# Will this change to a Trainium2 kernel pass its check?

The kernel runs 3 model parts in a row (pe, gru, lumina) on the 8 cores of one Trainium2 chip. It is written with Tile and Bass and kept as a source tree under src/, which a build step joins into one file. The check builds it, runs it in the instruction-level simulator with the race detector on, and compares the outputs with a reference. The source before the change passes.

## The change

~~~diff
--- a/src/common/sems.py
+++ b/src/common/sems.py
@@ -34,8 +34,8 @@
                     bank.append(Sem(tc, f"{engine}_{i}"))
                 assert not hasattr(self, name), name
                 setattr(self, name, bank[i].rebase())
-def close(nc, a, s, done, engines, early=(), dram=(), most=None, late=()):
-    named = [n for _, names in early for n in names]
+def close(nc, a, s, done, engines, early=(), dram=(), most=None, late=(), but=()):
+    named = [n for _, names in early for n in names] + list(but)
     for sem, names in early:
         done[(sem.sem, sem.n)] = a.whole(*names)
     if most:
--- a/src/lumina/mlp.py
+++ b/src/lumina/mlp.py
@@ -8,10 +8,11 @@
 def wires(tc):
     left = tc.alloc_semaphore("hid_left")
     return [Wire(tc, f"hid{m}", left) for m in CHUNKS]
-def hidden(nc, a, t, s, stream, tk, k):
+def hidden(nc, a, t, s, stream, tk, rows, k):
     if k == 0:
         for ticket in tk["lw_gu"]:
             stream.need(nc.tensor, ticket)
+        rows.need(nc.tensor)
     m, u = k // 2, k % 2
     s.sg.wait(nc.tensor, k - 1)
     s.hd.wait(nc.tensor, k - 1)
--- a/src/lumina/proj.py
+++ b/src/lumina/proj.py
@@ -5,9 +5,10 @@
     for odd in range(2):
         last = nc.vector.tensor_copy(t["lrb"][64 * odd : 64 * odd + 64, :, :], t["lrecv"][64:128, odd::2, 1, :])
     s.rb.up(last)
-def project(nc, a, t, s, stream, tk):
+def project(nc, a, t, s, stream, tk, heads):
     for ticket in tk["lw_o"]:
         stream.need(nc.tensor, ticket)
+    heads.need(nc.tensor)
     for i in range(12):
         if i == 8:
             s.rb.wait(nc.tensor, 1)
--- a/src/lumina/sections.py
+++ b/src/lumina/sections.py
@@ -48,28 +48,18 @@
             qkv.store_values(nc, a, t, s, u)
         attention.divide(nc, a, t, s)
         close(nc, a, s, done, "dve act pe", [(s.sd, ["lsend"])], [every])
-def early_rows(tc, a, t, k, stream, tk):
+def project(tc, a, t, k, ins, stream, tk, heads, rows, x):
     nc = tc.nc
-    s = Sems(tc, "le", own="yp fin", pe="pe")
-    done = {}
-    a.used.clear()
-    with tc.tile_critical(name="gru_early_rows", done=done):
-        gru_out.early(nc, a, t, k, s, stream, tk)
-        gru_out.store_early(nc, a, t, s)
-        s.pe.wait(nc.sync, 1)
-        close(nc, a, s, done, "act pe", [(s.yp, ["gyp"])])
-def project(tc, a, t, k, ins, stream, tk, heads):
-    nc = tc.nc
-    s = Sems(tc, "lo", own="ho xs fin", pe="pj fm mp px", act="rl rp mr", dve="rb m4 xt xm st fi fo hs hr m1 pr")
+    s = Sems(tc, "lo", own="ho xs yp fin", pe="pj fm mp px pe", act="rl rp mr", dve="rb m4 xt xm st fi fo hs hr m1 pr")
     done = {}
     a.used.clear()
     with tc.tile_critical(name="lumina_projection", done=done):
         tk["lw_down"] = [load.mlp_down(nc, t, ins, stream, 0)]
-        heads.need(nc.vector, nc.tensor)
+        heads.need(nc.vector)
         proj.pair_up(nc, t, s)
         s.m1.up(nc.vector.memset(t["lone"][:, :], 1.0))
         proj.permutation(nc, t, k, s)
-        proj.project(nc, a, t, s, stream, tk)
+        proj.project(nc, a, t, s, stream, tk, heads)
         proj.add(nc, a, t, s, stream, tk)
         ln.stats(nc, t, s, t["lxm"][:, :])
         ln.mix(nc, a, t, k, s, 2)
@@ -79,18 +69,26 @@
         ln.turn(nc, s, t["lh2_own"][:, :, :], t["lh2"][:, :])
         proj.deal(nc, a, t, s)
         mod.spread_own(nc, a, t, s)
-        warm(nc, a, t, 14, 5)
-        close(nc, a, s, done, "dve pe act", [(s.ho, ["lh2_own"]), (s.xs, ["lxs"])])
+        s.ho.wait(nc.gpsimd, 1)
+        rows.put(nc, t["lh2_all"][:, :, :, :], t["lh2_own"][:, :, :], repeat="R p q i -> S p R q i")
+        s.xs.wait(nc.gpsimd, 1)
+        x.put(nc, t["lx_all"][:, :], t["lxs"][:, :], rearrange="R (S i) f -> S (R i) f")
+        gru_out.early(nc, a, t, k, s, stream, tk)
+        gru_out.store_early(nc, a, t, s)
+        warm(nc, a, t, 6, 5)
+        for wire, names in ((rows, ["lh2_own", "lh2_all"]), (x, ["lxs", "lx_all"])):
+            done[(wire.left, wire.n)] = a.whole(*names)
+        close(nc, a, s, done, "dve pe act", [(s.yp, ["gyp"])], but=["lh2_own", "lh2_all", "lxs", "lx_all"])
 def last(tc, a, t, k, ins, stream, tk, rows, chunks, x):
     nc = tc.nc
     s = Sems(tc, "lm", own="hd y0 y1 fin", pe="pg pd", act="sg", dve="yt")
     done = {}
     a.used.clear()
     with tc.tile_critical(name="lumina_mlp", done=done):
-        rows.need(nc.tensor, nc.sync)
+        rows.need(nc.sync)
         tk["lw_down"].append(load.mlp_down(nc, t, ins, stream, 1))
         for i in mlp.STEPS:
-            mlp.hidden(nc, a, t, s, stream, tk, i)
+            mlp.hidden(nc, a, t, s, stream, tk, rows, i)
             mlp.silu(nc, a, t, s, i)
             mlp.multiply(nc, a, t, s, i)
         for m in mlp.CHUNKS:
--- a/src/schedule.py
+++ b/src/schedule.py
@@ -64,14 +64,10 @@
         tc.no_sync_barrier()
         heads.send(tc, (t["lrecv"][:, :, :, :], t["lsend"][:, :, :, :]), rearrange="R p S n i -> S p R n i")
         tc.no_sync_barrier()
-        sections.early_rows(tc, a, t, k, stream, tk)
         for buf in (y0_g, y0_e):
             pe_out.store(nc, buf, outs[0], pid == 0)
         tc.no_sync_barrier()
-        sections.project(tc, a, t, k, ins, stream, tk, heads)
-        tc.no_sync_barrier()
-        rows2.send(tc, (t["lh2_all"][:, :, :, :], t["lh2_own"][:, :, :]), repeat="R p q i -> S p R q i")
-        x.send(tc, (t["lx_all"][:, :], t["lxs"][:, :]), rearrange="R (S i) f -> S (R i) f")
+        sections.project(tc, a, t, k, ins, stream, tk, heads, rows2, x)
         tc.no_sync_barrier()
         first.send(2, gru_out.sends(t, y1), [y1[:, :]])
     tc.no_sync_barrier()
~~~

## Review

The diff calls rows.put, x.put, wire.left and wire.n inside a critical section where send stood before. This look asks where put, send and need are defined or used in src/.

~~~text
$ grep -rnE 'Wire\(|class Wire|def put|def send|def need|\.put\(|\.send\(|\.need\(|rows2|\bgyp\b|def early|def store_early' src
src/pe/proj.py:9:        stream.need(nc.vector, ticket)
src/pe/proj.py:14:    stream.need(nc.tensor, tk["row"]["ls_a"])
src/pe/proj.py:21:        stream.need(nc.vector, ticket)
src/pe/mlp.py:13:            stream.need(pe, ticket)
src/pe/mlp.py:28:        stream.need(nc.tensor, tk["w_down"][m // 4])
src/pe/mlp.py:55:        stream.need(nc.tensor, ticket)
src/pe/ln_m.py:11:        stream.need(nc.tensor, ticket)
src/pe/ln_a.py:8:        stream.need(nc.tensor, ticket)
src/pe/ln_a.py:19:        stream.need(pe, ticket)
src/pe/ln_a.py:38:        stream.need(eng, ticket)
src/pe/ln_a.py:46:    stream.need(nc.vector, tk["x", i])
src/pe/qkv.py:21:    stream.need(nc.gpsimd, tk["cs"][x])
src/pe/out.py:5:def send_g(t, buf):
src/pe/out.py:8:def send_e(t, buf):
src/gru/drive.py:15:            stream.need(pe, ticket)
src/gru/drive.py:34:        stream.need(pe, ticket)
src/gru/drive.py:42:        stream.need(nc.vector, ticket)
src/gru/recur.py:14:                stream.need(pe, tk["w_back"][q // 2])
src/gru/plan.py:26:    "gyp": ("D", 61440, (64, 768), BF),
src/gru/out.py:8:def early(nc, a, t, k, s, stream, tk):
src/gru/out.py:11:        stream.need(pe, ticket)
src/gru/out.py:19:def store_early(nc, a, t, s):
src/gru/out.py:22:        s.yp.up(nc.scalar.copy(t["gyp"][:, at : at + w], half(a, n)))
src/gru/out.py:25:        stream.need(nc.tensor, ticket)
src/gru/out.py:47:        stream.need(v, ticket)
src/gru/out.py:55:def sends(t, buf):
src/gru/out.py:57:    out = [(lambda rank: rows[rank, 0:4], t["gyp"][:, :])]
src/schedule.py:34:    rows, heads, rows2, x = (exchange.Wire(tc, n) for n in ("rows", "heads", "rows2", "x"))
src/schedule.py:55:        first.send(0, pe_out.send_g(t, y0_g), [y0_g[:, :]], QUIET)
src/schedule.py:57:        rows.send(tc, (t["hn_all"][:, :, :, :], t["hn_own"][:, :, :]), repeat="R p q i -> S p R q i")
src/schedule.py:59:        first.send(1, pe_out.send_e(t, y0_e), [y0_e[:, :]])
src/schedule.py:65:        heads.send(tc, (t["lrecv"][:, :, :, :], t["lsend"][:, :, :, :]), rearrange="R p S n i -> S p R n i")
src/schedule.py:73:        rows2.send(tc, (t["lh2_all"][:, :, :, :], t["lh2_own"][:, :, :]), repeat="R p q i -> S p R q i")
src/schedule.py:74:        x.send(tc, (t["lx_all"][:, :], t["lxs"][:, :]), rearrange="R (S i) f -> S (R i) f")
src/schedule.py:76:        first.send(2, gru_out.sends(t, y1), [y1[:, :]])
src/schedule.py:78:    l_out.send(tc, t, lambda: sections.last(tc, a, t, k, ins, stream, tk, rows2, chunks, x))
src/common/first.py:15:    def send(self, i, sends, wholes, lanes=0xFFFF):
src/common/stream.py:20:    def need(self, engine, ticket):
src/common/consts.py:31:    def early(self, nc):
src/common/exchange.py:16:class Wire:
(73 lines in all)
~~~

The list shows Wire at src/common/exchange.py:16 and sends at src/schedule.py:57, 65, 73 and 74; it printed no definition of put. This look asks what Wire.put, send and need increment and wait for, and which engine starts the exchange.

~~~text
$ cat -n src/common/exchange.py | sed -n '1,80p'
1	ALL = [list(range(8))]
2	def nothing():
3	    return None
4	def scatter(tc, pairs, pattern="R p S f -> S p R f", body=nothing):
5	    with tc.collective(replica_groups=ALL, shared_outs=[r for r, _ in pairs], sems=len(pairs)) as cc:
6	        made = body()
7	        for (recv, send), sem in zip(pairs, cc.sems):
8	            n = cc.remote_dma_broadcast_einops(recv, send, remote_sem=sem, rearrange=pattern)
9	            cc.wait_inc(sem, n, acquire=[recv])
10	    return made
11	def gather(tc, recv, send, pattern="R p f -> S p R f", hold=False, body=nothing):
12	    with tc.collective(replica_groups=ALL, shared_outs=[recv], sems=1) as cc:
13	        body()
14	        n = cc.remote_dma_broadcast_einops(recv, send, remote_sem=cc.sems[0], repeat=pattern)
15	        return cc.wait_inc(cc.sems[0], n, acquire=[recv], block_collective=hold)
16	class Wire:
17	    def __init__(self, tc, name, left=None):
18	        self.name, self.n = name, 0
19	        self.came, self.left = tc.alloc_semaphore(f"{name}_came"), left or tc.alloc_semaphore(f"{name}_left")
20	    def put(self, nc, recv, send, **pattern):
21	        nc.gpsimd.remote_dma_broadcast_einops(recv, send, remote_sem=self.came, local_sem=self.left, **pattern)
22	        self.n += 16
23	    def send(self, tc, *pairs, **pattern):
24	        done = {}
25	        with tc.tile_critical(name=f"send_{self.name}", done=done):
26	            for recv, send in pairs:
27	                self.put(tc.nc, recv, send, **pattern)
28	            done[(self.left, self.n)] = list({x.tensor.name: x.tensor.ap() for pair in pairs for x in pair}.values())
29	    def need(self, *engines):
30	        for engine in engines:
31	            engine.wait_ge(self.came, self.n)
~~~

Wire.put starts the broadcast on gpsimd, came counts arrivals, left counts departures, and each put adds 16 to n; send maps left to recv and send tensors. Next question: what does close in src/common/sems.py, edited in the diff, put into done, and what do up and wait of Sem compare?

~~~text
$ cat -n src/common/sems.py | sed -n '1,70p'
1	ENGINES = {"pe": "tensor", "act": "scalar", "dve": "vector", "pool": "gpsimd"}
2	class Sem:
3	    def __init__(self, tc, name):
4	        self.sem = tc.alloc_semaphore(name)
5	        self.n = self.base = 0
6	        self.seen = {}
7	    def rebase(self):
8	        self.base = self.n
9	        return self
10	    def count(self):
11	        return self.n - self.base
12	    def up(self, inst, by=1):
13	        inst.then_inc(self.sem, by)
14	        self.n += by
15	        return self.count()
16	    def wait(self, engine, value):
17	        key = str(engine.engine)
18	        value += self.base
19	        if value > self.base and value > self.seen.get(key, 0):
20	            engine.wait_ge(self.sem, value)
21	            self.seen[key] = value
22	class Sems:
23	    banks = {}
24	    @classmethod
25	    def start(cls):
26	        cls.banks.clear()
27	    def __init__(self, tc, section, own="", **by_engine):
28	        for name in own.split():
29	            setattr(self, name, Sem(tc, f"{section}_{name}"))
30	        for engine, names in by_engine.items():
31	            bank = self.banks.setdefault(engine, [])
32	            for i, name in enumerate(names.split()):
33	                if i == len(bank):
34	                    bank.append(Sem(tc, f"{engine}_{i}"))
35	                assert not hasattr(self, name), name
36	                setattr(self, name, bank[i].rebase())
37	def close(nc, a, s, done, engines, early=(), dram=(), most=None, late=()):
38	    named = [n for _, names in early for n in names]
39	    for sem, names in early:
40	        done[(sem.sem, sem.n)] = a.whole(*names)
41	    if most:
42	        done[(most.sem, most.n)] = a.touched(*named, *late)
43	    for e in engines.split():
44	        s.fin.up(getattr(nc, ENGINES[e]).drain(fusable=True))
45	    done[(s.fin.sem, s.fin.n)] = (a.whole(*late) if most else a.touched(*named)) + list(dram)
~~~

The diff moves gru_out.early and gru_out.store_early, which the first listing put at src/gru/out.py:8 and 19, behind the projection. This look asks which PSUM offsets and semaphores they use and what they wait for before writing.

~~~text
$ cat -n src/gru/out.py | sed -n '1,62p'
1	from concourse import mybir
2	from src.common.arena import BF
3	from src.gru import config as c
4	ALU = mybir.AluOpType
5	HALVES = ((0, 512), (512, 256))
6	def half(a, n):
7	    return a.bank(7, HALVES[n][1], rows=slice(64 * n, 64 * n + 64))
8	def early(nc, a, t, k, s, stream, tk):
9	    pe = nc.tensor
10	    for ticket in tk["gb_o"]:
11	        stream.need(pe, ticket)
12	    for n, (at, w) in enumerate(HALVES):
13	        pe.matmul(half(a, n), lhsT=k.ident[0:64, 0:64], rhs=t["y_g"][0:64, at : at + w], start=True, stop=False, skip_group_check=True)
14	        pe.matmul(half(a, n), lhsT=t["ones"][0:1, 0:64], rhs=t["gb_o"][:, at : at + w], start=False, stop=False, skip_group_check=True)
15	    for q in range(c.K):
16	        for n, (at, w) in enumerate(HALVES):
17	            last = pe.matmul(half(a, n), lhsT=t["gst"][:, q, 0:64], rhs=t["gw_o"][:, q, at : at + w], start=False, stop=q == c.K - 1, skip_group_check=True)
18	    s.pe.up(last)
19	def store_early(nc, a, t, s):
20	    s.pe.wait(nc.scalar, 1)
21	    for n, (at, w) in enumerate(HALVES):
22	        s.yp.up(nc.scalar.copy(t["gyp"][:, at : at + w], half(a, n)))
23	def last(nc, a, t, s, stream, tk):
24	    for ticket in tk["gw_o"]:
25	        stream.need(nc.tensor, ticket)
26	    s.r.wait(nc.tensor, c.STEPS)
27	    for q in range(c.K):
28	        s.hm.wait(nc.tensor, 2 * c.STEPS + 1 + q // 3)
29	        for g in range(c.FOLD):
30	            last = nc.tensor.matmul(a.bank(0, c.W, rows=slice(32 * g, 32 * g + 32)), lhsT=t["gst"][:, q, 64:96], rhs=t["gw_o"][:, q, c.W * g : c.W * g + c.W], start=q == 0, stop=q == c.K - 1, skip_group_check=True)
31	    s.pl.up(last)
32	def unfold(nc, a, t, s):
33	    s.yl.wait(nc.tensor, 1)
34	    for half in range(2):
35	        last = nc.tensor.matmul(a.bank(3, c.W, at=c.W * half), lhsT=t["gpick"][:, half, :], rhs=t["gy4"][:, :], start=True, stop=True, skip_group_check=True)
36	    s.pu.up(last)
37	def picks(nc, t, k, s):
38	    for half in range(2):
39	        pick = k.ident.rearrange("p (j b i) -> p j b i", j=2, b=2)[:, :, half, :]
40	        s.se.up(nc.vector.tensor_copy(t["gpick"][:, half, :].rearrange("p (d j i) -> p d j i", d=2, j=2), pick.unsqueeze(1).broadcast_to([128, 2, 2, 32])))
41	def store_unfolded(nc, a, t, s):
42	    s.pu.wait(nc.scalar, 1)
43	    s.yu.up(nc.scalar.copy(t["gyl"][:, :], a.bank(3, 2 * c.W)))
44	def residual(nc, t, s, stream, tk):
45	    v = nc.vector
46	    for ticket in tk["gb4"] + tk["gx4"]:
47	        stream.need(v, ticket)
48	    s.rs.up(v.tensor_tensor(out=t["gx4"][:, :], in0=t["gx4"][:, :], in1=t["gb4"][:, :], op=ALU.add))
49	def add_last(nc, a, t, s):
50	    s.pl.wait(nc.vector, 1)
51	    s.rs.wait(nc.vector, 1)
52	    s.yl.up(nc.vector.tensor_tensor(out=t["gy4"][:, :], in0=a.bank(0, c.W), in1=t["gx4"][:, :], op=ALU.add))
53	def buffer(nc):
54	    return nc.dram_tensor("y1_all", [c.STEPS * 128, c.D], BF)
55	def sends(t, buf):
56	    rows = buf[:, :].rearrange("(t r i) f -> r t i f", t=c.STEPS, r=8)
57	    out = [(lambda rank: rows[rank, 0:4], t["gyp"][:, :])]
58	    for g in range(2):
59	        cols = slice(2 * c.W * g, 2 * c.W * g + 2 * c.W)
60	        out.append((lambda rank, cols=cols: rows[rank, 4:6, :, cols], t["gyl"][32 * g : 32 * g + 32, :]))
61	    return out
~~~

close drains the named engines into fin and excludes early names and the new but names; out.py:7 uses bank 7, lines 13 to 17 read y_g, ones, gb_o, gst, gw_o, and line 22 writes gyp. This look asks where those tiles lie in src/gru/plan.py.

~~~text
$ cat -n src/gru/plan.py | sed -n '1,60p'
1	from src.common.arena import BF, F32
2	PLAN = {
3	    "w_in": ("B", 0, (128, 6, 2304), BF),
4	    "w_back": ("B", 27648, (128, 6, 2304), BF),
5	    "gw_o": ("B", 55296, (128, 6, 768), BF),
6	    "gy4": ("D", 27136, (128, 192), BF),
7	    "gb4": ("D", 27904, (128, 192), BF),
8	    "gxT": ("D", 38656, (128, 8, 96), BF),
9	    "gsel": ("D", 40192, (97, 6, 32), BF),
10	    "gdrz": ("D", 55296, (97, 1536), BF),
11	    "gdn": ("D", 25600, (97, 768), BF),
12	    "gh": ("D", 40960, (128, 192), F32),
13	    "gh0": ("D", 41728, (128, 192), BF),
14	    "gon": ("D", 42112, (128, 192), F32),
15	    "gst": ("D", 43008, (128, 6, 112), BF),
16	    "gst0": ("D", 44352, (128, 6, 32), BF),
17	    "ghb": ("D", 44736, (128, 192), BF),
18	    "gr": ("D", 45312, (128, 192), F32),
19	    "gz": ("D", 46080, (128, 192), F32),
20	    "gt": ("D", 49152, (128, 192), F32),
21	    "gn": ("D", 49920, (128, 192), F32),
22	    "gx4": ("D", 50688, (128, 192), BF),
23	    "gb_o": ("D", 51200, (1, 768), BF),
24	    "gpick": ("D", 52736, (128, 2, 128), BF),
25	    "gzh": ("D", 58368, (128, 192), F32),
26	    "gyp": ("D", 61440, (64, 768), BF),
27	    "gyl": ("D", 14336, (128, 384), BF),
28	}
~~~

The diff edits proj.project in src/lumina/proj.py, and bank 7 of out.py:7 may be shared. This look asks which banks and tiles pair_up, permutation, project, add and deal use.

~~~text
$ cat -n src/lumina/proj.py | sed -n '1,70p'
1	from concourse import mybir
2	from src.lumina import config as c
3	ALU = mybir.AluOpType
4	def pair_up(nc, t, s):
5	    for odd in range(2):
6	        last = nc.vector.tensor_copy(t["lrb"][64 * odd : 64 * odd + 64, :, :], t["lrecv"][64:128, odd::2, 1, :])
7	    s.rb.up(last)
8	def project(nc, a, t, s, stream, tk):
9	    for ticket in tk["lw_o"]:
10	        stream.need(nc.tensor, ticket)
11	    for i in range(12):
12	        if i == 8:
13	            s.rb.wait(nc.tensor, 1)
14	        left = t["lrecv"][:, i, 0, :] if i < 8 else t["lrb"][:, i - 8, :]
15	        w = t[("lw_o0", "lw_o1", "lw_ob")[i // 4]][:, i % 4, :]
16	        for g in range(4):
17	            last = nc.tensor.matmul(a.bank(0, c.W, rows=slice(32 * g, 32 * g + 32)), lhsT=left, rhs=w[:, c.W * g : c.W * g + c.W], start=i == 0, stop=i == 11, skip_group_check=True)
18	    s.pj.up(last)
19	def add(nc, a, t, s, stream, tk):
20	    v = nc.vector
21	    s.m4.up(v.tensor_scalar(t["mod4"][:, :], t["mod4"][:, :], 1.0, None, ALU.add))
22	    s.pj.wait(v, 1)
23	    s.xt.up(v.tensor_tensor(out=t["lt32"][:, :], in0=a.bank(0, c.W), in1=t["mod2"][:, :], op=ALU.mult))
24	    s.xt.wait(v, 1)
25	    s.xm.up(v.tensor_tensor(out=t["lxm"][:, :], in0=t["gyl"][:, :], in1=t["lt32"][:, :], op=ALU.add))
26	    s.xm.wait(v, 1)
27	def permutation(nc, t, k, s):
28	    cut = lambda x, pattern: x.rearrange(pattern, g=4, t=2)
29	    s.pr.up(nc.vector.tensor_copy(cut(t["lperm"][:, :], "p (t g i) -> p t g i"), cut(k.ident32[:, :], "p (g t i) -> p t g i")))
30	def deal(nc, a, t, s):
31	    s.pr.wait(nc.tensor, 1)
32	    s.xm.wait(nc.tensor, 1)
33	    s.px.up(nc.tensor.matmul(a.bank(7, c.W), lhsT=t["lperm"][:, :], rhs=t["lxm"][:, :], start=True, stop=True))
34	    s.px.wait(nc.scalar, 1)
35	    s.xs.up(nc.scalar.copy(t["lxs"][:, :], a.bank(7, c.W)))
~~~

proj.py:33 puts deal's product in bank 7 and proj.py:35 copies it on scalar, while out.py:13 rewrites bank 7 with no wait on xs or px visible; plan.py gave gyp D 61440. This look asks where the spread_own, turn, mix, warm and bank definitions are.

~~~text
$ grep -rnE 'def (spread_own|turn|mix|stats|warm|bank|whole|touched)|s\.xs\b|s\.px\b|bank\(7|"(lh2_all|lh2_own|lx_all|lxs|lxm|y_g|ones|lperm|lh2|mod4|mod2|lt32|gw_o|lw_down)":' src
src/pe/mlp.py:39:def turn_back(nc, a, t, k, s):
src/pe/plan.py:57:    "ones": ("D", 64000, (128, 128), BF),
src/pe/plan.py:65:    "y_g": ("D", 28672, (96, 1024), BF),
src/pe/ln_m.py:20:def stats(nc, a, t, s, own, n=0):
src/pe/ln_m.py:83:def turn_residual(nc, a, t, k, s, half):
src/pe/ln_a.py:6:def turn_vectors(nc, a, t, s, stream, tk):
src/pe/ln_a.py:45:def stats(nc, t, s, stream, tk, i):
src/gru/drive.py:46:def turn(nc, out, state, half):
src/gru/plan.py:5:    "gw_o": ("B", 55296, (128, 6, 768), BF),
src/gru/load.py:17:    k = {"gw_o": chunked(ins["gru_w_o"], t["gw_o"], stream, sp, 1)}
src/gru/out.py:7:    return a.bank(7, HALVES[n][1], rows=slice(64 * n, 64 * n + 64))
src/common/warm.py:1:def warm(nc, a, t, n, bank=7, times=4):
src/common/arena.py:35:    def bank(self, i, cols=BANK, rows=slice(0, 128), at=0):
src/common/arena.py:40:    def bank_bf(self, i, cols=2 * BANK, rows=slice(0, 128), at=0):
src/common/arena.py:42:    def whole(self, *names):
src/common/arena.py:48:    def touched(self, *but):
src/lumina/proj.py:33:    s.px.up(nc.tensor.matmul(a.bank(7, c.W), lhsT=t["lperm"][:, :], rhs=t["lxm"][:, :], start=True, stop=True))
src/lumina/proj.py:34:    s.px.wait(nc.scalar, 1)
src/lumina/proj.py:35:    s.xs.up(nc.scalar.copy(t["lxs"][:, :], a.bank(7, c.W)))
src/lumina/sections.py:83:        close(nc, a, s, done, "dve pe act", [(s.ho, ["lh2_own"]), (s.xs, ["lxs"])])
src/lumina/plan.py:34:    "lw_down": ("A", 36864, (128, 32, 384), BF),
src/lumina/plan.py:41:    "lperm": ("C", 8960, (128, 128), F32),
src/lumina/plan.py:42:    "lxs": ("C", 9472, (128, 384), F32),
src/lumina/plan.py:44:    "mod2": ("D", 4096, (128, 384), F32),
src/lumina/plan.py:46:    "mod4": ("D", 7168, (128, 384), F32),
src/lumina/plan.py:47:    "lt32": ("D", 10240, (128, 384), F32),
src/lumina/plan.py:48:    "lxm": ("D", 11776, (128, 384), F32),
src/lumina/plan.py:68:    "lh2_all": ("A", 12288, (128, 8, 12, 32), BF),
src/lumina/plan.py:72:    "lh2": ("A", 32256, (128, 384), BF),
src/lumina/plan.py:73:    "lh2_own": ("A", 33024, (128, 12, 32), BF),
src/lumina/plan.py:78:    "lx_all": ("B", 24576, (128, 384), F32),
src/lumina/mod.py:7:def turn_cond(nc, a, t, k, s, stream, tk):
src/lumina/mod.py:17:            last = nc.tensor.matmul(a.bank(7, c.W, rows=slice(32 * n, 32 * n + 1)), lhsT=t["condb"][:, ch : ch + 1], rhs=t["w_mod"][:, ch, c.W * n : c.W * n + c.W], start=ch == 0, stop=False)
src/lumina/mod.py:22:        last = nc.tensor.matmul(a.bank(7, c.W, rows=row), lhsT=t["ones"][row, 0:1], rhs=t["bmod"][row, :], start=False, stop=True)
src/lumina/mod.py:28:        s.mv.up(nc.scalar.copy(t["modv"][row, :], a.bank(7, c.W, rows=row)))
src/lumina/mod.py:55:def spread_own(nc, a, t, s):
src/lumina/ln.py:6:def stats(nc, t, s, x):
src/lumina/ln.py:13:def mix(nc, a, t, k, s, bank):
src/lumina/ln.py:29:def turn(nc, s, out, h):
src/lumina/qkv.py:39:    rot = a.bank(7, 512) if n == 2 else a.bank(6, 256, at=256)
(42 lines in all)
~~~

The listing put deal's write at proj.py:33 and copy at 35, both on bank 7, and showed no wait on xs in the source outside the diff; spread_own is at src/lumina/mod.py:55. This look asks whether spread_own makes the tensor engine wait for scalar work after that copy.

~~~text
$ cat -n src/lumina/mod.py | sed -n '30,75p'
30	    every = tc.nc.dram_tensor("mod_all", [8, 3, c.W], F32)
31	    exchange.gather(tc, every[:, :, :], t["modv"][0:65:32, :], "R p f -> S R p f")
32	    return every[:, :, :]
33	def load_halves(nc, t, every, stream):
34	    flat = every.rearrange("r o f -> (r o f)")[0 : 2 * c.D]
35	    return stream.load(nc.sync, t["modrow"][:, :], flat.rearrange("(r f) -> r f", r=4))
36	def columns(nc, a, t, k, s, stream, ticket):
37	    stream.need(nc.tensor, ticket)
38	    chunks = t["modrow"][:, :].rearrange("r (p q) -> r q p", q=c.K1)
39	    for q in range(c.K1):
40	        last = nc.tensor.transpose(a.bank(0, 4, at=4 * q), chunks[:, q, :], k.ident32[0:4, 0:4])
41	    s.mt.up(last)
42	def store_columns(nc, a, t, s):
43	    s.mt.wait(nc.vector, 1)
44	    ps = a.bank(0, 4 * c.K1).rearrange("p (q n h) -> p n h q", q=c.K1, n=2)
45	    cut = lambda x: x.rearrange("p (h q) -> p h q", h=2)
46	    nc.vector.tensor_copy(cut(t["modb"][:, :]), ps[:, 0])
47	    s.mc.up(nc.vector.tensor_scalar(cut(t["scaleT"][:, :]), ps[:, 1], 1.0, None, ALU.add))
48	def spread_rows(nc, a, t, s, stream, tk, i):
49	    for ticket in tk["mod_rows"]:
50	        stream.need(nc.tensor, ticket)
51	    s.mp.up(nc.tensor.matmul(a.bank(5 + i, c.W), lhsT=t["lgroup"][:, :], rhs=t["lmods"][:, i, :], start=True, stop=True))
52	def store_rows(nc, a, t, s, i):
53	    s.mp.wait(nc.scalar, i + 1)
54	    s.mr.up(nc.scalar.copy(t[f"mod{2 + i}"][:, :], a.bank(5 + i, c.W)))
55	def spread_own(nc, a, t, s):
56	    s.m1.wait(nc.tensor, 1)
57	    s.mp.up(nc.tensor.matmul(a.bank(6, c.W), lhsT=t["lone"][:, :], rhs=t["lm5row"][:, :], start=True, stop=True))
58	    s.mp.wait(nc.scalar, s.mp.count())
59	    s.mr.up(nc.scalar.copy(t["lm5"][:, :], a.bank(6, c.W)))
~~~

lh2_all is A 12288, lh2_own A 33024, lx_all B 24576, lw_down A 36864 and lxs C 9472. This look asks where lh2_all, lx_all and lh2_own lie in src/lumina/plan.py.

~~~text
$ cat -n src/lumina/plan.py | sed -n '20,84p'
20	    "lmv": ("D", 4064, (128, 4), F32),
21	    "lbv": ("D", 64512, (1, 192), BF),
22	    "lgp": ("D", 64256, (1, 128), BF),
23	    "lgs": ("D", 3008, (1, 4), BF),
24	    "lsb": ("D", 2944, (128, 4), F32),
25	    "lflag": ("D", 2976, (1, 1), I32),
26	    "lwqkv": ("D", 31744, (128, 6, 576), BF),
27	}
28	PLAN = {
29	    "lw_o0": ("A", 0, (128, 4, 1536), BF),
30	    "lw_o1": ("B", 27648, (128, 4, 1536), BF),
31	    "lw_ob": ("B", 39936, (128, 4, 1536), BF),
32	    "lw_gate": ("B", 0, (128, 12, 512), BF),
33	    "lw_up": ("B", 12288, (128, 12, 512), BF),
34	    "lw_down": ("A", 36864, (128, 32, 384), BF),
35	    "lout1": ("A", 61440, (128, 1536), BF),
36	    "lmods": ("C", 0, (4, 4, 384), F32),
37	    "lgroup": ("C", 6144, (4, 128), F32),
38	    "lone": ("C", 6656, (1, 128), F32),
39	    "lm5row": ("C", 7168, (1, 384), F32),
40	    "lrb": ("C", 8704, (128, 4, 32), BF),
41	    "lperm": ("C", 8960, (128, 128), F32),
42	    "lxs": ("C", 9472, (128, 384), F32),
43	    "lyt": ("C", 11008, (128, 384), F32),
44	    "mod2": ("D", 4096, (128, 384), F32),
45	    "mod3": ("D", 5632, (128, 384), F32),
46	    "mod4": ("D", 7168, (128, 384), F32),
47	    "lt32": ("D", 10240, (128, 384), F32),
48	    "lxm": ("D", 11776, (128, 384), F32),
49	    "lh1": ("D", 15872, (128, 192), BF),
50	    "hn_own": ("D", 27520, (128, 6, 32), BF),
51	    "hn_all": ("D", 22528, (128, 8, 6, 32), BF),
52	    "hn2": ("A", 37248, (128, 6, 256), BF),
53	    "lqg": ("A", 40320, (128, 3, 256), BF),
54	    "lsq": ("A", 41856, (128, 3, 256), BF),
55	    "lq0": ("A", 43392, (128, 3, 256), BF),
56	    "lrs": ("A", 44928, (128, 3, 256), BF),
57	    "ltmp": ("A", 46464, (128, 3, 256), BF),
58	    "lrope": ("A", 48000, (128, 3, 256), BF),
59	    "lk2": ("A", 49536, (64, 256), BF),
60	    "lV": ("A", 50048, (128, 2, 320), BF),
61	    "lP": ("A", 51328, (128, 3, 2, 256), BF),
62	    "lln": ("A", 60416, (128, 768), F32),
63	    "lnmx": ("A", 54400, (128, 4), BF),
64	    "lnmT": ("A", 54432, (128, 256), BF),
65	    "lrc": ("A", 54944, (128, 3, 256), F32),
66	    "lsend": ("A", 58016, (128, 8, 2, 32), BF),
67	    "lrecv": ("B", 52224, (128, 8, 2, 32), BF),
68	    "lh2_all": ("A", 12288, (128, 8, 12, 32), BF),
69	    "lsg": ("A", 18432, (128, 8, 128), F32),
70	    "lhid": ("A", 22528, (128, 4, 8, 128), BF),
71	    "lmodh": ("A", 30720, (128, 384), F32),
72	    "lh2": ("A", 32256, (128, 384), BF),
73	    "lh2_own": ("A", 33024, (128, 12, 32), BF),
74	    "lhid_all": ("B", 44032, (128, 4, 8, 128), BF),
75	    "lout0": ("B", 60416, (128, 1536), BF),
76	    "ly0": ("B", 63488, (128, 192), BF),
77	    "ly1": ("B", 63872, (128, 192), BF),
78	    "lx_all": ("B", 24576, (128, 384), F32),
79	    "lm5": ("B", 26112, (128, 384), F32),
80	}
~~~

mod.py:55-59 gives the tensor engine one wait, on m1, and a matmul in bank 6, so those lines put no tensor wait on the copy at proj.py:35; src/lumina/plan.py shows lh2_all at A 12288 and src/gru/plan.py gyp in D. This look asks what stands in the old project section between its first and last lines.

~~~text
$ cat -n src/lumina/sections.py | sed -n '44,104p'
44	            qkv.scale_square(nc, t, s, j)
45	        qkv.turn(nc, a, t, s, (0, 1))
46	        qkv.turn(nc, a, t, s, (2,))
47	        for u in range(2):
48	            qkv.store_values(nc, a, t, s, u)
49	        attention.divide(nc, a, t, s)
50	        close(nc, a, s, done, "dve act pe", [(s.sd, ["lsend"])], [every])
51	def early_rows(tc, a, t, k, stream, tk):
52	    nc = tc.nc
53	    s = Sems(tc, "le", own="yp fin", pe="pe")
54	    done = {}
55	    a.used.clear()
56	    with tc.tile_critical(name="gru_early_rows", done=done):
57	        gru_out.early(nc, a, t, k, s, stream, tk)
58	        gru_out.store_early(nc, a, t, s)
59	        s.pe.wait(nc.sync, 1)
60	        close(nc, a, s, done, "act pe", [(s.yp, ["gyp"])])
61	def project(tc, a, t, k, ins, stream, tk, heads):
62	    nc = tc.nc
63	    s = Sems(tc, "lo", own="ho xs fin", pe="pj fm mp px", act="rl rp mr", dve="rb m4 xt xm st fi fo hs hr m1 pr")
64	    done = {}
65	    a.used.clear()
66	    with tc.tile_critical(name="lumina_projection", done=done):
67	        tk["lw_down"] = [load.mlp_down(nc, t, ins, stream, 0)]
68	        heads.need(nc.vector, nc.tensor)
69	        proj.pair_up(nc, t, s)
70	        s.m1.up(nc.vector.memset(t["lone"][:, :], 1.0))
71	        proj.permutation(nc, t, k, s)
72	        proj.project(nc, a, t, s, stream, tk)
73	        proj.add(nc, a, t, s, stream, tk)
74	        ln.stats(nc, t, s, t["lxm"][:, :])
75	        ln.mix(nc, a, t, k, s, 2)
76	        ln.unmix(nc, a, t, s, 2)
77	        ln.rstd(nc, t, k, s)
78	        ln.normalize_second(nc, t, s)
79	        ln.turn(nc, s, t["lh2_own"][:, :, :], t["lh2"][:, :])
80	        proj.deal(nc, a, t, s)
81	        mod.spread_own(nc, a, t, s)
82	        warm(nc, a, t, 14, 5)
83	        close(nc, a, s, done, "dve pe act", [(s.ho, ["lh2_own"]), (s.xs, ["lxs"])])
84	def last(tc, a, t, k, ins, stream, tk, rows, chunks, x):
85	    nc = tc.nc
86	    s = Sems(tc, "lm", own="hd y0 y1 fin", pe="pg pd", act="sg", dve="yt")
87	    done = {}
88	    a.used.clear()
89	    with tc.tile_critical(name="lumina_mlp", done=done):
90	        rows.need(nc.tensor, nc.sync)
91	        tk["lw_down"].append(load.mlp_down(nc, t, ins, stream, 1))
92	        for i in mlp.STEPS:
93	            mlp.hidden(nc, a, t, s, stream, tk, i)
94	            mlp.silu(nc, a, t, s, i)
95	            mlp.multiply(nc, a, t, s, i)
96	        for m in mlp.CHUNKS:
97	            mlp.send(nc, t, s, chunks[m], m)
98	            mlp.down(nc, a, t, s, stream, tk, chunks[m], m)
99	        mlp.finish(nc, a, t, s, x)
100	        done[(chunks[0].left, sum(wire.n for wire in chunks))] = []
101	        close(nc, a, s, done, "dve act pe", [(s.y0, ["ly0"]), (s.y1, ["ly1"])])
~~~

The diff makes gpsimd wait for ho at 1 before it sends lh2_own. This look asks in src/lumina/ln.py how often turn raises ho and on which engine, and which banks and tensor waits mix uses.

~~~text
$ cat -n src/lumina/ln.py | sed -n '1,45p'
1	from concourse import mybir
2	from src.common import norm
3	from src.lumina import config as c
4	AF = mybir.ActivationFunctionType
5	ALU = mybir.AluOpType
6	def stats(nc, t, s, x):
7	    v = nc.vector
8	    s.st.up(v.bn_stats(out=t["lraw"][:, 0:6], in_=x))
9	    s.st.wait(v, s.st.count())
10	    s.st.up(v.bn_aggr(out=t["lmv"][:, 0:2], in_=t["lraw"][:, 0:6]))
11	    s.st.wait(v, s.st.count())
12	    s.fi.up(norm.fold_in(nc, t["lmv"][:, 0:2]))
13	def mix(nc, a, t, k, s, bank):
14	    s.fi.wait(nc.tensor, s.fi.count())
15	    s.fm.up(norm.fold_mix(nc, a.bank(bank, 2), k.mix4, t["lmv"][:, 0:2]))
16	def unmix(nc, a, t, s, bank):
17	    s.fm.wait(nc.vector, s.fm.count())
18	    s.fo.up(nc.vector.tensor_copy(t["lmv"][:, 0:2], a.bank(bank, 2)))
19	    s.fo.wait(nc.vector, s.fo.count())
20	    s.fo.up(norm.fold_out(nc, t["lmv"][:, 0:2]))
21	def rstd(nc, t, k, s):
22	    mv = t["lmv"]
23	    s.fo.wait(nc.scalar, s.fo.count())
24	    s.rl.wait(nc.scalar, s.rl.up(nc.scalar.activation(mv[:, 2:3], mv[:, 1:2], AF.Ln, scale=-1.0, bias=k.eps6[:, 0:1])))
25	    s.rp.up(nc.scalar.activation(mv[:, 2:3], mv[:, 2:3], AF.Exp, scale=-0.5))
26	def normalize(nc, t, s, out, x):
27	    s.rp.wait(nc.vector, s.rp.count())
28	    s.hr.up(norm.normalize(nc, out, x, t["lmv"][:, 0:1], t["lmv"][:, 2:3]))
29	def turn(nc, s, out, h):
30	    s.hr.wait(nc.vector, s.hr.count())
31	    s.ho.up(nc.vector.transpose(out, h.rearrange("p (i q) -> p q i", q=out.shape[1])))
32	def normalize_second(nc, t, s):
33	    v = nc.vector
34	    s.hs.up(v.scalar_tensor_tensor(t["lmodh"][:, :], t["lxm"][:, :], t["lmv"][:, 0:1], t["mod4"][:, :], ALU.subtract, ALU.mult))
35	    s.rp.wait(v, s.rp.count())
36	    s.hs.wait(v, 1)
37	    s.hr.up(v.scalar_tensor_tensor(t["lh2"][:, :], t["lmodh"][:, :], t["lmv"][:, 2:3], t["mod3"][:, :], ALU.mult, ALU.add))
~~~

The grep put bank at src/common/arena.py:35, whole at 42 and touched at 48. This look asks whether bank(7) of the early matmuls is the same memory as bank(7) of deal, and whether bank or touched adds any wait.

~~~text
$ cat -n src/common/arena.py | sed -n '1,60p'
1	from concourse import mybir
2	BF = mybir.dt.bfloat16
3	F32 = mybir.dt.float32
4	I32 = mybir.dt.int32
5	SIZE = {BF: 2, F32: 4, I32: 4}
6	REGIONS = {"A": (0, 65536), "B": (65536, 65536), "C": (131072, 16384), "D": (147456, 65344)}
7	TOTAL = 212800
8	BANK = 512
9	class Tensors(dict):
10	    def __init__(self, used):
11	        super().__init__()
12	        self.used = used
13	    def __getitem__(self, name):
14	        self.used.add(name)
15	        return super().__getitem__(name)
16	class Arena:
17	    def __init__(self, nc):
18	        self.nc = nc
19	        base = -(-nc.sbuf_base // 32) * 32
20	        self.slab = nc.alloc_sbuf_tensor("arena_slab", [128, TOTAL], mybir.dt.uint8)
21	        self.base = base
22	        self.pairs = [nc.alloc_psum_tensor(f"banks{2 * i}{2 * i + 1}", [128, 2 * BANK], F32) for i in range(4)]
23	        self.used = set()
24	        self.t = Tensors(self.used)
25	    def place(self, plan):
26	        for name, (region, offset, shape, dtype) in plan.items():
27	            start, room = REGIONS[region]
28	            size = SIZE[dtype]
29	            for n in shape[1:]:
30	                size *= n
31	            assert offset % 32 == 0 and offset + size <= room, (name, offset, size, room)
32	            assert name not in self.t, name
33	            self.t[name] = self.nc.alloc_sbuf_tensor_at(name, list(shape), dtype, offset=self.base + start + offset)
34	        return self.t
35	    def bank(self, i, cols=BANK, rows=slice(0, 128), at=0):
36	        start = BANK * (i % 2) + at
37	        assert start + cols <= 2 * BANK
38	        self.used.add(i // 2)
39	        return self.pairs[i // 2][rows, start : start + cols]
40	    def bank_bf(self, i, cols=2 * BANK, rows=slice(0, 128), at=0):
41	        return self.bank(i, cols // 2, rows, at // 2).bitcast(BF)
42	    def whole(self, *names):
43	        out = []
44	        for n in names:
45	            x = self.pairs[n] if isinstance(n, int) else dict.__getitem__(self.t, n)
46	            out.append(x[tuple(slice(None) for _ in x.shape)])
47	        return out
48	    def touched(self, *but):
49	        names = [n for n in self.used if n not in but]
50	        return self.whole(*sorted(names, key=str))
~~~

arena.py:35-39 returns the same pair and start for the bank 7 calls at out.py:7 and proj.py:33 and 35 and adds no wait; ln.py:31 raises ho once on vector, so gpsimd's wait at 1 covers lh2_own; the printed sections.py has turn, deal, spread_own in that order. Question for the check: does the first early matmul collide with deal's scalar copy?

## Verdict

1. The change moves gru_out.early and store_early behind deal and spread_own in one critical section and starts both puts there.
2. Before, sections.py:51-60 and 61-83 were two critical sections, each declaring its touched tiles and banks in done, so bank 7 likely passed between them under Tile's ordering.
3. Now deal's matmul fills bank 7 (proj.py:33) and scalar copies that bank to lxs (proj.py:35), raising xs. out.py:13 then starts a matmul in bank 7, rows 0 to 63, columns 0 to 511. arena.py:35-39 maps both to the same pair and start and adds no wait.
4. Between them the tensor engine has the m1 wait and a bank 6 matmul (mod.py:56-57), then the gb_o tickets (out.py:10-11). m1 comes from the vector memset at sections.py:70, and the tickets are loads. None of these orders the scalar copy. The grep for s.xs showed proj.py:35 and sections.py:83; the diff's wait on xs is on gpsimd, not tensor.
5. The sends: ho is raised once (ln.py:31) and xs once, and gpsimd waits for each at 1. The left counts of 16 guard the named tiles.
6. Still open: arrivals at lh2_all and lx_all on other cores, the fifth shared pe semaphore, and the moved needs on tensor; weighed as less likely.
7. The heaviest risk is the bank 7 overwrite racing with the scalar read: a data race.

Forecast: data race.

## The check

~~~text
tile_stack_pe_gru_lumina.py: 49 modules, 2282 lines
E   concourse.bass_interp.WorkerRaceCondition: Worker process crashed during simulation: 1 (exit code 1), 2 (exit code 1), 3 (exit code 1), 4 (exit code 1), 5 (exit code 1), 6 (exit code 1), 7 (exit code 1), 8 (exit code 1)
E   Worker 1 raised bass_rust.PsumBankConflict: PSUM bank conflict (core 0): PE WRITE(banks67) and the earlier Activation READ(banks67) both use PSUM bank 7, partitions 0-31, and nothing orders them: the earlier instruction is Activation instruction #170 and engine PE is only synchronized with Activation instructions through #167. Two engines may not access one 2048-byte PSUM bank within the same 32-partition quadrant at the same time, reads included and whether or not their bytes overlap (here partitions 0-127 on Activation and 0-63 on PE): the bank is one single-ported RAM per partition and the hardware does not arbitrate. On trn2 the NEFF runs to completion and NRT reports TRAINIUM_NC_ERROR_TYPE_PSUM_COLLISION (NRT_EXEC_COMPLETED_WITH_ERR, code 1004), a colliding read can return corrupted data and a colliding Activation or DVE write is mostly dropped; measured for every pairing of a PE write, an Activation read or write and a DVE read or write in one block, clean across quadrants and across banks. Order the two with a semaphore wait, or put them on different banks. (neuron-cc's sc
E   Prior Instruction I-4741 : ACT TensorCopy wait:S[la_fin]>=3 out=[dt.float32@timed_kernel/lxs_232_set:[[384, 128], [1, 384]]] in=[dt.float32@banks67_set+512:[[1024, 128], [1, 384]]]  update:S[lo_xs]++1 layer=timed_kernel
E   Current Instruction I-4750 :  PE Matmult wait:S[g_yg]>=2 out=[dt.float32@banks67_set+512:[[1024, 64], [1, 512]]] in=[dt.bfloat16@timed_kernel/y_g_168_set:[[1024, 64], [1, 512]], dt.bfloat16@timed_kernel/cst_94_set:[[384, 64], [1, 64]]] start_tensor_calc=True stop_tensor_calc=False tile_size=(64, 64) tile_position=(0, 0)  layer=timed_kernel
E   Prior READ AP: PhysicalAccessPattern(ap=[[1024, 128], [1, 384]], offset=512, dtype=dt.float32, dynamic_ap_info=None, memref='banks67', memsetref='banks67_set', shape_register=None, bass_ap=None)
E   Current WRITE AP: PhysicalAccessPattern(ap=[[1024, 64], [1, 512]], offset=512, dtype=dt.float32, dynamic_ap_info=None, memref='banks67', memsetref='banks67_set', shape_register=None, bass_ap=None)
E   Prior Instruction Traceback:
E     File "test_sim_stack_pe_gru_lumina.py", line 1161, in test_tile_stack_pe_gru_lumina
E       _rtest()
E     File "test_sim_stack_pe_gru_lumina.py", line 867, in test_tile_stack_pe_gru_lumina
E       _ret = tile_stack_pe_gru_lumina_kernel(tc, ins, outs)
E     File "src/main.py:8, in tile_stack_pe_gru_lumina_kernel
E       schedule__run(tc, ins, outs)
E     File "src/schedule.py:70, in schedule__run
E       lumina_sections__project(tc, a, t, k, ins, stream, tk, heads, rows2, x)
E     File "src/lumina/sections.py:70, in lumina_sections__project
E       lumina_proj__deal(nc, a, t, s)
E     File "src/lumina/proj.py:36, in lumina_proj__deal
E       s.xs.up(nc.scalar.copy(t["lxs"][:, :], a.bank(7, lumina_config__W)))
E   Current Instruction Traceback:
E     File "test_sim_stack_pe_gru_lumina.py", line 1161, in test_tile_stack_pe_gru_lumina
E       _rtest()
E     File "test_sim_stack_pe_gru_lumina.py", line 867, in test_tile_stack_pe_gru_lumina
E       _ret = tile_stack_pe_gru_lumina_kernel(tc, ins, outs)
E     File "src/main.py:8, in tile_stack_pe_gru_lumina_kernel
E       schedule__run(tc, ins, outs)
E     File "src/schedule.py:70, in schedule__run
E       lumina_sections__project(tc, a, t, k, ins, stream, tk, heads, rows2, x)
E     File "src/lumina/sections.py:76, in lumina_sections__project
E       gru_out__early(nc, a, t, k, s, stream, tk)
E     File "src/gru/out.py:13, in gru_out__early
E       pe.matmul(gru_out__half(a, n), lhsT=k.ident[0:64, 0:64], rhs=t["y_g"][0:64, at : at + w], start=True, stop=False, skip_group_check=True)
E   (The other workers' errors are in this exception's `raised`, and on stderr.)
1 failed
~~~

## Finding the cause

The answer is yes: I-4750, the tensor write of bank 7, ran unordered after I-4741, the scalar read. The changed section in src/lumina/sections.py is read to ask where a tensor wait on xs can stand.

~~~text
$ cat -n src/lumina/sections.py | sed -n '28,100p'
28	        for j in range(3):
29	            qkv.add_bias(nc, a, t, s, j)
30	        qkv.root(nc, a, t, k, s, (0, 1))
31	        qkv.root(nc, a, t, k, s, (2,))
32	        for i in range(2):
33	            attention.exponentials(nc, a, t, s, i)
34	        attention.invert(nc, a, t, s)
35	        for i in range(3):
36	            mod.store_rows(nc, a, t, s, i)
37	        s.gr.up(nc.vector.tensor_copy(t["lgroup"][:, :].rearrange("k (g m) -> k g m", g=4), k.ident32[0:4, 0:4].unsqueeze(2).broadcast_to([4, 4, 32])))
38	        s.on.up(nc.vector.memset(t["lV"][:, :, :], 1.0))
39	        nc.vector.memset(t["lsend"][0:64, :, 1, :], 0.0)
40	        s.on.wait(nc.vector, 1)
41	        rows.need(nc.vector)
42	        qkv.spread(nc, t, s)
43	        for j in range(3):
44	            qkv.scale_square(nc, t, s, j)
45	        qkv.turn(nc, a, t, s, (0, 1))
46	        qkv.turn(nc, a, t, s, (2,))
47	        for u in range(2):
48	            qkv.store_values(nc, a, t, s, u)
49	        attention.divide(nc, a, t, s)
50	        close(nc, a, s, done, "dve act pe", [(s.sd, ["lsend"])], [every])
51	def project(tc, a, t, k, ins, stream, tk, heads, rows, x):
52	    nc = tc.nc
53	    s = Sems(tc, "lo", own="ho xs yp fin", pe="pj fm mp px pe", act="rl rp mr", dve="rb m4 xt xm st fi fo hs hr m1 pr")
54	    done = {}
55	    a.used.clear()
56	    with tc.tile_critical(name="lumina_projection", done=done):
57	        tk["lw_down"] = [load.mlp_down(nc, t, ins, stream, 0)]
58	        heads.need(nc.vector)
59	        proj.pair_up(nc, t, s)
60	        s.m1.up(nc.vector.memset(t["lone"][:, :], 1.0))
61	        proj.permutation(nc, t, k, s)
62	        proj.project(nc, a, t, s, stream, tk, heads)
63	        proj.add(nc, a, t, s, stream, tk)
64	        ln.stats(nc, t, s, t["lxm"][:, :])
65	        ln.mix(nc, a, t, k, s, 2)
66	        ln.unmix(nc, a, t, s, 2)
67	        ln.rstd(nc, t, k, s)
68	        ln.normalize_second(nc, t, s)
69	        ln.turn(nc, s, t["lh2_own"][:, :, :], t["lh2"][:, :])
70	        proj.deal(nc, a, t, s)
71	        mod.spread_own(nc, a, t, s)
72	        s.ho.wait(nc.gpsimd, 1)
73	        rows.put(nc, t["lh2_all"][:, :, :, :], t["lh2_own"][:, :, :], repeat="R p q i -> S p R q i")
74	        s.xs.wait(nc.gpsimd, 1)
75	        x.put(nc, t["lx_all"][:, :], t["lxs"][:, :], rearrange="R (S i) f -> S (R i) f")
76	        gru_out.early(nc, a, t, k, s, stream, tk)
77	        gru_out.store_early(nc, a, t, s)
78	        warm(nc, a, t, 6, 5)
79	        for wire, names in ((rows, ["lh2_own", "lh2_all"]), (x, ["lxs", "lx_all"])):
80	            done[(wire.left, wire.n)] = a.whole(*names)
81	        close(nc, a, s, done, "dve pe act", [(s.yp, ["gyp"])], but=["lh2_own", "lh2_all", "lxs", "lx_all"])
82	def last(tc, a, t, k, ins, stream, tk, rows, chunks, x):
83	    nc = tc.nc
84	    s = Sems(tc, "lm", own="hd y0 y1 fin", pe="pg pd", act="sg", dve="yt")
85	    done = {}
86	    a.used.clear()
87	    with tc.tile_critical(name="lumina_mlp", done=done):
88	        rows.need(nc.sync)
89	        tk["lw_down"].append(load.mlp_down(nc, t, ins, stream, 1))
90	        for i in mlp.STEPS:
91	            mlp.hidden(nc, a, t, s, stream, tk, rows, i)
92	            mlp.silu(nc, a, t, s, i)
93	            mlp.multiply(nc, a, t, s, i)
94	        for m in mlp.CHUNKS:
95	            mlp.send(nc, t, s, chunks[m], m)
96	            mlp.down(nc, a, t, s, stream, tk, chunks[m], m)
97	        mlp.finish(nc, a, t, s, x)
98	        done[(chunks[0].left, sum(wire.n for wire in chunks))] = []
99	        close(nc, a, s, done, "dve act pe", [(s.y0, ["ly0"]), (s.y1, ["ly1"])])
~~~

The old early section also made sync wait on pe at 1 (old line 59) and the change dropped that wait. This look asks where mlp_down is used and where the stream and warm definitions are.

~~~text
$ grep -rnE 'def mlp_down|def load|def warm|nc\.sync|s\.pe\.|lw_down' src
src/pe/front.py:113:        s.pv.wait(nc.sync, 5)
src/pe/front.py:114:        s.pj.wait(nc.sync, 7)
src/pe/front.py:116:        s.ro.wait(nc.sync, 7)
src/pe/mlp_section.py:14:        s.gm.wait(nc.sync, 1)
src/pe/mlp_section.py:17:        s.up.wait(nc.sync, mlp.M // 2)
src/pe/mlp_section.py:19:        s.up.wait(nc.sync, mlp.M)
src/pe/back.py:48:        s.sd.wait(nc.sync, 1)
src/pe/back.py:50:        s.pj.wait(nc.sync, 3)
src/pe/load.py:7:    sp, act = nc.sync, nc.scalar
src/pe/load.py:27:    k, sp = {}, nc.sync
src/pe/load.py:38:    return [stream.load(nc.sync, t["w_down"][:, 4 * m : 4 * m + 4, :], w[:, 4 * m : 4 * m + 4, :]) for m in parts]
src/pe/out.py:13:    nc.sync.dma_start(out=out[rows, :], in_=buf[:, :], cond=here, max_dma_last_dim=2048)
src/gru/section.py:54:                s.yg.wait(nc.sync, 2)
src/gru/section.py:83:def loads(nc, t, s, ins, stream, tk, step):
src/gru/section.py:84:    sp = nc.sync
src/gru/load.py:7:    return {"w_in": [stream.load(nc.sync, t["w_in"][:, 3 * m : 3 * m + 3, :], w[:, 3 * m : 3 * m + 3, :]) for m in range(2)]}
src/gru/load.py:9:    return {"w_back": chunked(ins["gru_w_back"], t["w_back"], stream, nc.sync, 3)}
src/gru/load.py:11:    sp = nc.sync
src/gru/load.py:16:    sp = nc.sync
src/gru/load.py:22:    return [stream.load(nc.sync, t["gx4"][32 * g : 32 * g + 32, :], t["y_g"][64:96, c.W * g : c.W * g + c.W]) for g in range(c.FOLD)]
src/gru/out.py:18:    s.pe.up(last)
src/gru/out.py:20:    s.pe.wait(nc.scalar, 1)
src/schedule.py:40:        pid = nc.sync.partition_id()
src/schedule.py:76:    nc.sync.dma_start(out=outs[1][:, :], in_=y1[:, :], cond=pid == 0, max_dma_last_dim=2048)
src/common/warm.py:1:def warm(nc, a, t, n, bank=7, times=4):
src/common/stream.py:7:    def load(self, queue, out, in_, **how):
src/common/rope.py:1:def load(stream, queue, source, csrow, j, blocks):
src/build.py:158:def load(name):
src/lumina/sections.py:57:        tk["lw_down"] = [load.mlp_down(nc, t, ins, stream, 0)]
src/lumina/sections.py:88:        rows.need(nc.sync)
src/lumina/sections.py:89:        tk["lw_down"].append(load.mlp_down(nc, t, ins, stream, 1))
src/lumina/mlp.py:37:    for ticket in tk["lw_down"]:
src/lumina/mlp.py:42:            last = nc.tensor.matmul(a.bank(4 + h, HALF), lhsT=t["lhid_all"][:, m, r, :], rhs=t["lw_down"][:, 4 * r + m, HALF * h : HALF * h + HALF], start=m + r == 0, stop=m + r == 10)
src/lumina/attention_true_max.py:6:def load_flag(nc, t):
src/lumina/plan.py:34:    "lw_down": ("A", 36864, (128, 32, 384), BF),
src/lumina/mod.py:33:def load_halves(nc, t, every, stream):
src/lumina/mod.py:35:    return stream.load(nc.sync, t["modrow"][:, :], flat.rearrange("(r f) -> r f", r=4))
src/lumina/load.py:8:    sp, k = nc.sync, {}
src/lumina/load.py:14:    return stream.load(nc.sync, t["w_mod"][:, 4 * m : 4 * m + 4, :], w[:, 4 * m : 4 * m + 4, :])
src/lumina/load.py:16:    return {"lqkv": [stream.load(nc.sync, t["lwraw"][:, m, :, :].rearrange("p (h q) n -> p h (q n)", h=2), ins[name].rearrange("(h p q) n -> p h (q n)", h=2, q=c.K1))
(50 lines in all)
~~~

The error names src/schedule.py:70 as the caller of the changed section. This look asks what stands before and after that call.

~~~text
$ cat -n src/schedule.py | sed -n '25,85p'
25	    a.place(LUMINA_EARLY)
26	    a.place(GRU_PLAN)
27	    a.place(LUMINA_PLAN)
28	    nc.vector.memset(t["ones"][:, :], 1.0)
29	    nc.vector.memset(t["V"][:, :, 64:128], 1.0)
30	    k.early(nc)
31	    k.sums(nc)
32	    tc.no_sync_barrier()
33	    stream = Stream(tc)
34	    rows, heads, rows2, x = (exchange.Wire(tc, n) for n in ("rows", "heads", "rows2", "x"))
35	    chunks = mlp.wires(tc)
36	    def before_mix():
37	        tk = front.section(tc, a, t, k, ins, stream)
38	        tc.no_sync_barrier()
39	        load.own_rows(nc, t, ins)
40	        pid = nc.sync.partition_id()
41	        tc.no_sync_barrier()
42	        attention_true_max.again(tc, a, t, k)
43	        return tk, (pid, nc.scalar.partition_id())
44	    tk, (pid, pid_act) = exchange.scatter(tc, [(t["recv"][:, :, :], t["send"][:, :, :])], body=before_mix)
45	    back.section(tc, a, t, k, ins, stream, tk)
46	    every = mod.gather(tc, t)
47	    mlp_section.section(tc, a, t, k, ins, stream, tk, every)
48	    tc.no_sync_barrier()
49	    (y0_g, y0_e), y1 = pe_out.buffers(nc), gru_out.buffer(nc)
50	    flag = l_true_max.load_flag(nc, t)
51	    tc.no_sync_barrier()
52	    with to_first(tc, [x[:, :] for x in (y0_g, y0_e, y1)], 3, "y") as first:
53	        gru_section.section(tc, a, t, k, ins, stream, tk)
54	        tc.no_sync_barrier()
55	        first.send(0, pe_out.send_g(t, y0_g), [y0_g[:, :]], QUIET)
56	        tc.no_sync_barrier()
57	        rows.send(tc, (t["hn_all"][:, :, :, :], t["hn_own"][:, :, :]), repeat="R p q i -> S p R q i")
58	        tc.no_sync_barrier()
59	        first.send(1, pe_out.send_e(t, y0_e), [y0_e[:, :]])
60	        tc.no_sync_barrier()
61	        sections.attend(tc, a, t, k, ins, stream, tk, every, rows)
62	        l_load.own_mod5(nc, t, every, pid)
63	        l_true_max.again(tc, a, t, k, flag)
64	        tc.no_sync_barrier()
65	        heads.send(tc, (t["lrecv"][:, :, :, :], t["lsend"][:, :, :, :]), rearrange="R p S n i -> S p R n i")
66	        tc.no_sync_barrier()
67	        for buf in (y0_g, y0_e):
68	            pe_out.store(nc, buf, outs[0], pid == 0)
69	        tc.no_sync_barrier()
70	        sections.project(tc, a, t, k, ins, stream, tk, heads, rows2, x)
71	        tc.no_sync_barrier()
72	        first.send(2, gru_out.sends(t, y1), [y1[:, :]])
73	    tc.no_sync_barrier()
74	    l_out.send(tc, t, lambda: sections.last(tc, a, t, k, ins, stream, tk, rows2, chunks, x))
75	    tc.no_sync_barrier()
76	    nc.sync.dma_start(out=outs[1][:, :], in_=y1[:, :], cond=pid == 0, max_dma_last_dim=2048)
77	    l_out.store(nc, t, outs[2], (pid == 0, pid_act == 0))
~~~

The answer is that a tensor wait on xs can stand between src/lumina/sections.py:75 and 76; the grep did not print the target of mlp_down or the body of warm. Question for the run: does a tensor wait on xs remove the bank 7 conflict, and does any other failure follow?

The message names PSUM bank 7: the scalar read I-4741, the copy to lxs in proj.deal (src/lumina/proj.py:36), and the tensor write I-4750, the first matmul of gru_out.early (src/gru/out.py:13), are unordered. Tensor is synchronized with scalar only through instruction #167, and the copy is #170. I-4750 waits for g_yg, not lo_xs. deal's matmul and the early matmul both take bank 7; scalar waits for px and raises xs, but the added wait on xs at src/lumina/sections.py:74 is on gpsimd, which does not hold the tensor engine. The change set this off by placing gru_out.early at sections.py:76, behind deal in the same critical section; before, it was a separate, earlier section.

~~~diff
--- a/src/lumina/sections.py
+++ b/src/lumina/sections.py
@@ -73,6 +73,7 @@
         rows.put(nc, t["lh2_all"][:, :, :, :], t["lh2_own"][:, :, :], repeat="R p q i -> S p R q i")
         s.xs.wait(nc.gpsimd, 1)
         x.put(nc, t["lx_all"][:, :], t["lxs"][:, :], rearrange="R (S i) f -> S (R i) f")
+        s.xs.wait(nc.tensor, 1)
         gru_out.early(nc, a, t, k, s, stream, tk)
         gru_out.store_early(nc, a, t, s)
         warm(nc, a, t, 6, 5)
~~~

The bank 7 conflict is likely gone, because the tensor engine then starts the early matmuls after the scalar copy has raised xs. The wait adds no cycle, since that copy needs px, which stands earlier on the tensor engine. The check likely passes.

~~~text
tile_stack_pe_gru_lumina.py: 49 modules, 2283 lines
Relative error of output 0 in the simulator: 3.136e-03
Relative error of output 1 in the simulator: 4.228e-03
Relative error of output 2 in the simulator: 4.836e-03
1 passed
~~~

## Why

The change moved gru_out.early behind proj.deal, into the same critical section of src/lumina/sections.py. deal's product lies in PSUM bank 7, and scalar copies it to lxs and raises xs (src/lumina/proj.py:36). The first matmul of early (src/gru/out.py:13) writes bank 7 again, while the added wait on xs stood on gpsimd. Worker 1 raised PsumBankConflict between that scalar read and that tensor write. Adding s.xs.wait(nc.tensor, 1) before early, as the one edit, made the check pass.

To carry away: with both uses of bank 7 in one section, deal first, a wait on xs by gpsimd left the tensor engine's rewrite unordered and a wait by tensor held, while the source before the change passed with early in a separate section ahead of deal.

Read before the verdict: src/common/exchange.py:1-80, src/common/sems.py:1-70, src/gru/out.py:1-62, src/gru/plan.py:1-60, src/lumina/proj.py:1-70, src/lumina/mod.py:30-75, src/lumina/plan.py:20-84, src/lumina/sections.py:44-104, src/lumina/ln.py:1-45, src/common/arena.py:1-60.
